# Will this change to a Trainium2 kernel pass its check?

The kernel runs 3 model parts in a row (loftr, wavlm, wan) on the 8 cores of one Trainium2 chip. It is written with Tile and Bass and kept as a source tree under src/, which a build step joins into one file. The check builds it, runs it in the instruction-level simulator with the race detector on, and compares the outputs with a reference. The source before the change passes.

## The change

~~~diff
--- a/src/common/attend.py
+++ b/src/common/attend.py
@@ -1,13 +1,14 @@
 from concourse import mybir
 from src.common import softmax
 BF16 = mybir.dt.bfloat16
-def weights(h, k, *, score, banks, p, pT, neg, total, turn_banks):
+def weights(h, k, *, score, banks, p, pT, neg, total, turn_banks, fill):
     nc, pe, act, dve = h.nc, h.pe, h.act, h.dve
     scored = []
     for b, bank in enumerate(banks):
         for i in range(2):
             ins = score(2 * b + i, bank[:, i * 256 : (i + 1) * 256])
         scored.append(pe.up(ins))
+    fill(3)
     done = {}
     exps = {}
     def maxima(b):
@@ -29,6 +30,8 @@
         view = bank[:, 0:384].bitcast(BF16)
         for i in range(3):
             pair = part * 3 + i
+            if pair in (2, 4):
+                fill(1)
             pe.wait(dve, ready[pair // 2])
             for rt in range(2):
                 at = (i * 2 + rt) * 128
--- a/src/schedule.py
+++ b/src/schedule.py
@@ -82,17 +82,16 @@
     wavlm.feed_forward(h, k, w)
     x.scatter(*((flat(w[f"w_parts{c}"]), flat(w[f"w_part{c}"])) for c in range(2)))
     y0.send(x, l["l_ynat"], w["w_parts1"][:, :, :, :])
-    wan.modulation(h, k, n, 1)
-    x.gather((n["n_modg1"][:, :].rearrange("p (r c) -> p r c", r=8), n["n_msend1"][:, :]))
     wan.rope_tables(h, k, n)
-    wan.keep_warm(h, k, 14)
+    wan.keep_warm(h, k, 8)
     with s.block(h, "stream_cq1", gate=w["w_parts1"]):
         wan_loads.square(s, n, ins, "cq", range(1, 2))
     wavlm.finish(h, k, w)
     wan.input_norm(h, k, n, w)
     x.gather((flat(n["n_ng"]), flat3(n["n_wn"])))
-    wan.spread_rest(h, n)
-    wan.keep_warm(h, k, 20)
+    wan.modulation(h, k, n, 1)
+    x.gather((n["n_modg1"][:, :].rearrange("p (r c) -> p r c", r=8), n["n_msend1"][:, :]))
+    wan.keep_warm(h, k, 10)
     with s.block(h, "stream_cq3", gate=n["n_ng"]):
         wan_loads.square(s, n, ins, "cq", range(2, 4))
         wan_loads.square(s, n, ins, "o", range(0, 2))
@@ -109,6 +108,7 @@
     wan.self_attention(h, k, n)
     x.scatter((flat(n["n_recv"]), flat(n["n_send"])))
     wan.keep_warm(h, k, 14)
+    wan.spread_rest(h, n)
     wan.zeros(h, n)
     wavlm.rows_out(h, k, w)
     with s.block(h, "stream_last", gate=n["n_recv"]):
--- a/src/wan/tokens.py
+++ b/src/wan/tokens.py
@@ -34,6 +34,7 @@
         h, banks=h.bank[2:4], w=quarters(t, "o"), x=mix, bias=t["n_bias"][:, 0, :], pick=k["pick64"],
         ready=[lambda: pe.wait(dve, mixB), lambda: None])
     pe.holds(*(t[f"n_wo{q}"] for q in range(4)), t["n_recv"], at=done[1])
+    filler(h, k, h.bank[5])(3)
     x2 = gated(h, t, banks=h.bank[2:4], done=done, gate=GATE1, base=lambda b: y, out="n_x2")
     counts = []
     for b in range(2):
@@ -56,6 +57,7 @@
             kk = 6 * b + i
             ins = nc.tensor.matmul(total, lhsT=k["ones"][:, :], rhs=t["n_sq"][:, kk, :], start=kk == 0, stop=kk == KT - 1)
     act.wait(pe, pe.up(ins))
+    filler(h, k, h.bank[0])(4)
     scale = norms.rsqrt(h, t["n_rs"][:, :], total, 1.0 / D, EPS, factor=math.log(SCALE))
     dve.wait(act, scale)
     rs = t["n_rs"][:, :].unsqueeze(1).unsqueeze(1).to_broadcast([128, 3, 2, N])
@@ -75,7 +77,8 @@
             )
         return ins
     done = attend.weights(
-        h, k, score=score, banks=h.bank[0:3], p=t["n_p2"], pT=t["n_pT2"], neg=t["n_neg"], total=t["n_tot"], turn_banks=h.bank[3:5]
+        h, k, score=score, banks=h.bank[0:3], p=t["n_p2"], pT=t["n_pT2"], neg=t["n_neg"], total=t["n_tot"], turn_banks=h.bank[3:5],
+        fill=filler(h, k, h.bank[7]),
     )
     for part in range(2):
         bank = h.bank[part]
--- a/src/wavlm/attend.py
+++ b/src/wavlm/attend.py
@@ -1,5 +1,6 @@
 from concourse import mybir
 from src.common import attend
+from src.common.warm import filler
 from src.wavlm.config import N
 BF16 = mybir.dt.bfloat16
 def window_attention(h, k, t):
@@ -12,6 +13,7 @@
         )
     done = attend.weights(
         h, k, score=score, banks=h.bank[0:3], p=t["w_p"], pT=t["w_pT"], neg=t["w_neg"], total=t["w_sum"], turn_banks=h.bank[3:5],
+        fill=filler(h, k, h.bank[7]),
     )
     for part in range(2):
         bank = h.bank[part]
--- a/src/wavlm/layer.py
+++ b/src/wavlm/layer.py
@@ -24,7 +24,7 @@
 def attention(h, k, t):
     with h.section("wavlm_attend"):
         attend.window_attention(h, k, t)
-        h.pe.holds(*_names(t, "kg", "qbd", "pos", "p", "vn", "pT"), k["ident"], k["flip"], *h.bank[0:5])
+        h.pe.holds(*_names(t, "kg", "qbd", "pos", "p", "vn", "pT"), k["ident"], k["flip"], *h.bank[0:5], h.bank[7])
         h.act.holds(*_names(t, "p", "pT", "neg", "sum", "mixT"), *h.bank[0:5])
         h.dve.holds(*_names(t, "p", "pT", "neg", "sum", "mixT"), *h.bank[0:5])
 def close_attention(h, k, t, src, view):
~~~

## Review

The change moves modulation, its gather and spread_rest in src/schedule.py and adds filler calls on banks 0, 5 and 7. How does src/schedule.py order the sections around the moved lines?

~~~text
$ cat -n src/schedule.py | sed -n '1,80p'
1	from src.common import consts
2	from src.common.arena import Arena, BF16
3	from src.common.exchange import ROWS, Exchange
4	from src.common.lanes import Hands, Lane
5	from src.common.root import Rows
6	from src.common.stream import Stream
7	from src.loftr import front as loftr_front
8	from src.loftr import layer as loftr
9	from src.loftr import plan as loftr_plan
10	from src.loftr.config import NA, NB
11	from src.wan import layer as wan
12	from src.wan import loads as wan_loads
13	from src.wan import plan as wan_plan
14	from src.wavlm import layer as wavlm
15	from src.wavlm import plan as wavlm_plan
16	from src.wavlm import qkv as wavlm_loads
17	from src.wavlm.exchange import window
18	def flat(t, pattern="p a b c -> p a (b c)"):
19	    return t[:, :, :, :].rearrange(pattern)
20	def flat3(t):
21	    return t[:, :, :].rearrange("p a b -> p (a b)")
22	def run(tc, ins, outs):
23	    nc = tc.nc
24	    arena = Arena(nc)
25	    h = Hands(tc)
26	    s = Stream(tc)
27	    x = Exchange(tc)
28	    s.small, s.rows, s.late, s.bias = (Lane(tc, None, n) for n in ("small", "rows", "late", "bias"))
29	    k = arena.plan(consts.ROWS)
30	    l, w, n = arena.plan(loftr_plan.ROWS), arena.plan(wavlm_plan.ROWS), arena.plan(wan_plan.ROWS)
31	    ins = {name: v[:] for name, v in ins.items()}
32	    ins["table"] = nc.inline_tensor(consts.table_data(), name="table_in")[:, :]
33	    ins["percore"] = nc.inline_tensor(consts.per_core_data().reshape(8 * 128, consts.PER_CORE), name="percore_in")[:, :]
34	    y0, y1 = Rows(nc, "y0_all", NA + NB, BF16), Rows(nc, "y1_all", NA, BF16)
35	    loftr.opening(h, s, k, l, ins)
36	    with s.block(h, "stream_loftr", small=[s.late, s.bias]):
37	        wan_loads.mem_rows(s, n, ins)
38	        wan_loads.cross_columns(s, n, ins)
39	        wan_loads.bias_rows(s.late, nc.sync, n, ins)
40	        for rows in (y0, y1):
41	            rows.clear(s.bias, nc.sync, k["zero"])
42	    wavlm.zeros(h, k, w)
43	    x.scatter((l["l_got"][:, :], l["l_send"][:, :]), pattern=ROWS)
44	    with s.block(h, "stream_loftr_o", gate=l["l_got"]):
45	        loftr_front.later_loads(s, l, ins, ("o",))
46	    loftr.queries(h, k, l)
47	    loftr.prefix(h, k, l)
48	    x.scatter((l["l_pab"][:, :], l["l_pre"][:, :]), pattern=ROWS)
49	    loftr.inside(h, k, l)
50	    wan.mem_columns(h, k, n)
51	    with s.block(h, "stream_wavlm", gate=l["l_pab"], small=[s.late, s.bias]):
52	        loftr_front.later_loads(s, l, ins, ("mup", "mdown"))
53	        wavlm_loads.bias_loads(s.bias, nc.sync, w, ins)
54	        wavlm_loads.loads(s, w, ins, ("k", "v", "q"))
55	        wavlm_loads.small_loads(h, s.late, nc.sync, k, w, ins)
56	        wan_loads.vector_rows(h, s.late, nc.sync, k["rows2"], ins)
57	    loftr.closing(h, k, l, n)
58	    loftr.feed_forward(h, k, l)
59	    wavlm.project(h, s, k, w, l["l_y"], l["l_y"][:, :, 0:NA])
60	    window(x, w)
61	    loftr.rows_out(h, k, l)
62	    wan.keep_warm(h, k, 16)
63	    with s.block(h, "stream_raw", gate=w["w_vn"]):
64	        wavlm_loads.loads(s, w, ins, ("o",))
65	        wan_loads.mod_columns(h, s, n, ins, 0)
66	        wavlm_loads.ffn_loads(s, w, ins)
67	        wan_loads.slot_columns(h, s, n, ins)
68	    wavlm.attention(h, k, w)
69	    wavlm.vector_table(h, k, w)
70	    wan.cond(h, k, n)
71	    wan.modulation(h, k, n, 0)
72	    x.gather((n["n_modg0"][:, :].rearrange("p (r c) -> p r c", r=8), n["n_msend0"][:, :]))
73	    wavlm.close_attention(h, k, w, l["l_y"], l["l_y"][:, :, 0:NA])
74	    x.gather(*((flat(w[f"w_xg{c}"]), flat3(w[f"w_nb{c}"])) for c in range(2)))
75	    wan.spread(h, k, n)
76	    wan.fold(h, n, range(0, 6))
77	    wan.keep_warm(h, k, 14)
78	    with s.block(h, "stream_mod", gate=w["w_xg1"], small=[s.late]):
79	        wan_loads.late_small(h, s.late, nc.sync, n, ins)
80	        wan_loads.mod_columns(h, s, n, ins, 1)
~~~

Lines 1 to 80 show modulation 0, its gather, spread and fold before stream_mod loads mod_columns 1 at line 80; the rest was not shown. What follows from line 80?

~~~text
$ cat -n src/schedule.py | sed -n '80,140p'
80	        wan_loads.mod_columns(h, s, n, ins, 1)
81	        wan_loads.square(s, n, ins, "cq", range(0, 1))
82	    wavlm.feed_forward(h, k, w)
83	    x.scatter(*((flat(w[f"w_parts{c}"]), flat(w[f"w_part{c}"])) for c in range(2)))
84	    y0.send(x, l["l_ynat"], w["w_parts1"][:, :, :, :])
85	    wan.modulation(h, k, n, 1)
86	    x.gather((n["n_modg1"][:, :].rearrange("p (r c) -> p r c", r=8), n["n_msend1"][:, :]))
87	    wan.rope_tables(h, k, n)
88	    wan.keep_warm(h, k, 14)
89	    with s.block(h, "stream_cq1", gate=w["w_parts1"]):
90	        wan_loads.square(s, n, ins, "cq", range(1, 2))
91	    wavlm.finish(h, k, w)
92	    wan.input_norm(h, k, n, w)
93	    x.gather((flat(n["n_ng"]), flat3(n["n_wn"])))
94	    wan.spread_rest(h, n)
95	    wan.keep_warm(h, k, 20)
96	    with s.block(h, "stream_cq3", gate=n["n_ng"]):
97	        wan_loads.square(s, n, ins, "cq", range(2, 4))
98	        wan_loads.square(s, n, ins, "o", range(0, 2))
99	    wan.queries_keys(h, k, n)
100	    x.gather((n["n_sg"][:, :], n["n_srow"][:, :]), pattern="R p f -> S (R p) f")
101	    x.after(n["n_sg"][:, :])
102	    x.gather((n["n_kv2g"][:, :, :, :, :].rearrange("p r t a c -> p r (t a c)"), flat3(n["n_kvs2"][:, :, :, :].rearrange("p t a c -> p t (a c)"))),
103	             stream="quiet")
104	    wan.values_rope(h, k, n)
105	    wan.keep_warm(h, k, 6, bank=5)
106	    x.settle("quiet")
107	    with s.block(h, "stream_co", gate=n["n_sg"]):
108	        wan_loads.square(s, n, ins, "o", range(2, 4))
109	    wan.self_attention(h, k, n)
110	    x.scatter((flat(n["n_recv"]), flat(n["n_send"])))
111	    wan.keep_warm(h, k, 14)
112	    wan.zeros(h, n)
113	    wavlm.rows_out(h, k, w)
114	    with s.block(h, "stream_last", gate=n["n_recv"]):
115	        wan_loads.square(s, n, ins, "co", range(0, 4))
116	    wan.token_stages(h, k, n, w)
117	    with s.block(h, "stream_ffn"):
118	        wan_loads.feed_forward(s, n, ins)
119	    x.gather(*((flat(n[f"n_hg{c}"]), flat3(n[f"n_h3{c}"])) for c in range(4)))
120	    y1.send(x, w["w_ynat"], n["n_hg3"][:, :, :, :])
121	    gate = nc.sync.keepalive_nop([nc.sync.lower_ap(n["n_hg3"][:, :, :, :])])
122	    with tc.issue_after(gate.ins):
123	        y0.store(nc.sync, outs[0][0 : 8 * NA, :], 0, NA)
124	        y0.store(nc.sync, outs[0][8 * NA :, :], NA, NB)
125	        y1.store(nc.sync, outs[1][:, :])
126	    wan.keep_warm(h, k, 12)
127	    x.settle_all()
128	    wan.feed_forward(h, k, n)
129	    x.scatter(*((flat(n[f"n_parts{c}"]), flat(n[f"n_part{c}"])) for c in range(4)))
130	    wan.finish(h, k, n)
131	    yall = [n[f"n_yall{b}"] for b in range(2)]
132	    x.direct([y[:, :, :] for y in yall], lambda rank: [(y[:, rank, :], n[f"n_ynat{b}"][:, :]) for b, y in enumerate(yall)],
133	             lambda rank: [0], "root")
134	    x.settle_all()
135	    for b, y in enumerate(yall):
136	        dst = outs[2][:, b * 768 : b * 768 + 768].rearrange("(r p) f -> p r f", p=NA)
137	        (nc.sync, nc.scalar)[b].dma_start(out=dst, in_=y[:, :, :])
~~~

The earlier lines show the schedule and do not show what a section declares. How do modulation, spread_rest, keep_warm and the other functions of the wan layer declare their holds?

~~~text
$ cat -n src/wan/layer.py | sed -n '1,80p'
1	from src.common import ffn
2	from src.common.lanes import GELU
3	from src.common.warm import warm
4	from src.wan import close, crosskv, mod, qkv, rope, selfatt, tokens
5	from src.wan.config import B_UP, KA, KB, KT, QA, QB, UP_ROWS, UP_TILES
6	def _names(t, *ns):
7	    return [t["n_" + n] for n in ns]
8	def cond(h, k, t):
9	    with h.section("wan_cond"):
10	        mod.silu(h, k, t)
11	        h.act.holds(t["n_mods"], k["vecs2"])
12	        h.dve.holds(*_names(t, "sc", "mods"), k["vecs2"])
13	def modulation(h, k, t, part):
14	    with h.section(f"wan_mod{part}"):
15	        mod.columns(h, k, t, h.bank[7], part)
16	        h.pe.holds(*_names(t, f"wmod{part}", "sc"), h.bank[7])
17	        h.dve.holds(t[f"n_msend{part}"], k["vecs2"], h.bank[7])
18	def keep_warm(h, k, count, bank=7):
19	    with h.section("warm"):
20	        warm(h, k, h.bank[bank], count)
21	        h.pe.holds(k["ident"], h.bank[bank])
22	def mem_columns(h, k, t):
23	    with h.section("wan_mem"):
24	        crosskv.turn_mem(h, k, t, h.bank[0:3])
25	        h.pe.holds(*_names(t, "mem", "memT"), k["ident"], *h.bank[0:3])
26	        h.act.holds(t["n_memT"], h.bank[1])
27	        h.dve.holds(t["n_memT"], h.bank[0], h.bank[2])
28	def spread(h, k, t):
29	    with h.section("wan_spread"):
30	        mod.slot_bias(h, k, t, h.bank[5], mod.spread(h, t, 0))
31	        h.pe.holds(*_names(t, "raw", "mod0"), h.bank[5])
32	        h.dve.holds(*_names(t, "mod0", "modg0", "mods", "bslot", "btmp"), k["vecs2"], k["percore"], h.bank[5])
33	def spread_rest(h, t):
34	    with h.section("wan_spread_rest"):
35	        mod.spread(h, t, 1)
36	        h.dve.holds(*_names(t, "modg1", "mods"))
37	def fold(h, t, rows):
38	    with h.section("wan_fold"):
39	        mod.fold(h, t, rows)
40	        h.act.holds(*_names(t, "raw", "mods", "junk32"))
41	        h.dve.holds(*_names(t, "raw", "mods", "wf", "junk32"))
42	def rope_tables(h, k, t):
43	    with h.section("wan_tables"):
44	        rope.tables(h, k, t, h.bank[4:6])
45	        h.pe.holds(t["n_dup"], k["ident"], *h.bank[4:6])
46	        h.act.holds(t["n_cs"], h.bank[5])
47	        h.dve.holds(*_names(t, "csn", "dup", "cs"), h.bank[4])
48	def input_norm(h, k, t, w):
49	    with h.section("wan_input"):
50	        close.input_norm(h, k, t, w, lambda i: None)
51	        h.pe.holds(w["w_y"], w["w_sq"], k["ones"], *h.bank[6:8])
52	        h.act.holds(w["w_c"], w["w_sq"], w["w_rs"], h.bank[7])
53	        h.dve.holds(w["w_y"], w["w_c"], w["w_rs"], t["n_wn"], *h.bank[6:8])
54	def queries_keys(h, k, t):
55	    with h.section("wan_qk"):
56	        qkv.project(h, k, t)
57	        h.pe.holds(*_names(t, "ng", "wf", "sqr"), k["cols"], *h.bank[0:6])
58	        h.act.holds(*_names(t, "sqr", "bslot"), *h.bank[0:6])
59	        h.dve.holds(*_names(t, "kq", "bslot"), k["vecs2"], *h.bank[0:6])
60	def values_rope(h, k, t):
61	    with h.section("wan_rope"):
62	        done = []
63	        for i, slot in enumerate((KA, KB, QA, QB)):
64	            done.append(rope.rotate(
65	                h, k, t, at=qkv.AT[slot], n=qkv.WIDTH[slot], bank=h.bank[i], buffer=i % 2, free=done[i - 2] if i > 1 else 0,
66	                table=512 if slot == QB else 0))
67	        qkv.values(h, t)
68	        h.pe.holds(*_names(t, "ng", "wf", "kq"), k["swap"], *h.bank[0:4], *h.bank[6:8])
69	        h.act.holds(t["n_v"], *h.bank[6:8])
70	        h.dve.holds(*_names(t, "v", "kq", "cs", "t1", "t2", "rot"), *h.bank[0:4], *h.bank[6:8])
71	def self_attention(h, k, t):
72	    with h.section("wan_selfatt"):
73	        keys, rq = selfatt.scales(h, k, t)
74	        selfatt.attention(h, k, t, keys, rq)
75	        h.pe.holds(*_names(t, "sg", "rot", "p", "v", "pT"), k["ones"], k["ident"], *h.bank)
76	        h.act.holds(*_names(t, "rk", "rq", "p", "neg", "tot", "pT", "send", "bslot"), *h.bank)
77	        h.dve.holds(*_names(t, "rk", "rq", "rot", "p", "neg", "tot", "pT", "send", "bslot"), k["percore"], *h.bank)
78	def zeros(h, t):
79	    with h.section("wan_zeros"):
80	        h.pool.up(h.nc.gpsimd.memset(t["n_q2p"][:, :, 1:3, :], 0.0))
~~~

The printed layer shows modulation 1 on bank 7. Hazard to check: filler on banks 5 and 0 overwriting live data. How does the token section use its banks?

~~~text
$ cat -n src/wan/tokens.py | sed -n '1,80p'
1	import math
2	from concourse import mybir
3	from src.common import attend, matmul, norms
4	from src.common.warm import filler
5	from src.wan.crosskv import pieces
6	from src.wan.config import D, EPS, GATE1, KT, N, SCALE, SCALE2, SHIFT2
7	ALU, ACT = mybir.AluOpType, mybir.ActivationFunctionType
8	def tiles(bank, n=N):
9	    return bank[:, 0 : 6 * n].rearrange("p (k n) -> p k n", n=n)
10	def quarters(t, name):
11	    return lambda k: t[f"n_w{name}{k // 3}"][:, k % 3, :]
12	def gated(h, t, *, banks, done, gate, base, out, at=0):
13	    nc, dve = h.nc, h.dve
14	    counts = []
15	    for b, bank in enumerate(banks):
16	        cols = slice(at + 6 * b, at + 6 * b + 6)
17	        dve.wait(h.pe, done[b])
18	        dve.then(nc.vector.tensor_tensor(
19	            t[out][:, cols, :], tiles(bank), t["n_mods"][:, gate + 6 * b : gate + 6 * b + 6].unsqueeze(2).to_broadcast([128, 6, N]), ALU.mult))
20	        counts.append(dve.up(nc.vector.tensor_tensor(t[out][:, cols, :], t[out][:, cols, :], base(b), ALU.add)))
21	    return counts
22	def halves(wait, counts):
23	    return [lambda c=c: wait(c) for c in counts]
24	def output(h, k, t, y, meanwhile):
25	    nc, pe, act, dve = h.nc, h.pe, h.act, h.dve
26	    recv = t["n_recv"]
27	    pairs = recv[:, :, :, :].rearrange("p (j e) a n -> p j e a n", e=2)
28	    mixB = dve.up(nc.vector.tensor_tensor(t["n_mixB"][:, :, :], pairs[:, :, 0, 1, :], pairs[:, :, 1, 1, :], ALU.add))
29	    meanwhile()
30	    def mix(head):
31	        j, i = divmod(head, 3)
32	        return t["n_mixB"][:, j, :] if i == 1 else recv[:, 2 * j + i // 2, 0, :]
33	    done = matmul.square(
34	        h, banks=h.bank[2:4], w=quarters(t, "o"), x=mix, bias=t["n_bias"][:, 0, :], pick=k["pick64"],
35	        ready=[lambda: pe.wait(dve, mixB), lambda: None])
36	    pe.holds(*(t[f"n_wo{q}"] for q in range(4)), t["n_recv"], at=done[1])
37	    x2 = gated(h, t, banks=h.bank[2:4], done=done, gate=GATE1, base=lambda b: y, out="n_x2")
38	    counts = []
39	    for b in range(2):
40	        act.wait(dve, x2[b])
41	        counts.append(act.up(nc.scalar.copy(t["n_x2b"][:, 6 * b : 6 * b + 6, :], t["n_x2"][:, 6 * b : 6 * b + 6, :])))
42	    return counts
43	def queries(h, k, t, x2b):
44	    nc, pe, act, dve = h.nc, h.pe, h.act, h.dve
45	    banks = h.bank[5:7]
46	    done = matmul.square(
47	        h, banks=banks, w=quarters(t, "cq"), x=t["n_x2b"], bias=t["n_bias"][:, 1, :], pick=k["pick64"],
48	        ready=halves(lambda c: pe.wait(act, c), x2b))
49	    pe.holds(*(t[f"n_wcq{q}"] for q in range(4)), at=done[1])
50	    total = h.bank[7][:, 0:N]
51	    for b, bank in enumerate(banks):
52	        act.wait(pe, done[b])
53	        sq = act.up(nc.scalar.activation(t["n_sq"][:, 6 * b : 6 * b + 6, :], tiles(bank), ACT.Square))
54	        pe.wait(act, sq)
55	        for i in range(6):
56	            kk = 6 * b + i
57	            ins = nc.tensor.matmul(total, lhsT=k["ones"][:, :], rhs=t["n_sq"][:, kk, :], start=kk == 0, stop=kk == KT - 1)
58	    act.wait(pe, pe.up(ins))
59	    scale = norms.rsqrt(h, t["n_rs"][:, :], total, 1.0 / D, EPS, factor=math.log(SCALE))
60	    dve.wait(act, scale)
61	    rs = t["n_rs"][:, :].unsqueeze(1).unsqueeze(1).to_broadcast([128, 3, 2, N])
62	    for b, bank in enumerate(banks):
63	        out = t["n_q2p"][:, 3 * b : 3 * b + 3, 0:4:3, :]
64	        ins = nc.vector.tensor_tensor(out, bank[:, 0:384].rearrange("p (a e n) -> p a e n", e=2, n=N), rs, ALU.mult)
65	    return dve.up(ins)
66	def cross(h, k, t, q):
67	    have = []
68	    nc, pe, act, dve = h.nc, h.pe, h.act, h.dve
69	    pe.wait(dve, q)
70	    def score(pair, out):
71	        for hh in range(2):
72	            ins = nc.tensor.matmul(
73	                out, lhsT=t["n_q2p"][:, pair, 2 * hh : 2 * hh + 2, :], rhs=t["n_k2T"][:, 2 * pair + hh, :],
74	                start=hh == 0, stop=hh == 1, skip_group_check=True,
75	            )
76	        return ins
77	    done = attend.weights(
78	        h, k, score=score, banks=h.bank[0:3], p=t["n_p2"], pT=t["n_pT2"], neg=t["n_neg"], total=t["n_tot"], turn_banks=h.bank[3:5]
79	    )
80	    for part in range(2):
~~~

The printed layer shows the first part of src/wan/layer.py and does not show the token section. What does token_stages hold for each engine and for which banks?

~~~text
$ cat -n src/wan/layer.py | sed -n '78,140p'
78	def zeros(h, t):
79	    with h.section("wan_zeros"):
80	        h.pool.up(h.nc.gpsimd.memset(t["n_q2p"][:, :, 1:3, :], 0.0))
81	        h.pool.holds(t["n_q2p"])
82	def token_stages(h, k, t, w):
83	    with h.section("wan_tokens"):
84	        x2b = tokens.output(h, k, t, w["w_y"][:, :, :], lambda: crosskv.normal_keys(h, k, t))
85	        crosskv.turn_keys(h, k, t, [h.bank[i] for i in (0, 1, 4)])
86	        q = tokens.queries(h, k, t, x2b)
87	        cmix = tokens.cross(h, k, t, q)
88	        x3b = tokens.cross_output(h, k, t, cmix)
89	        tokens.second_norm(h, k, t, x3b)
90	        h.table(GELU)
91	        h.pe.holds(*_names(t, "mixB", "bias", "x2b", "sq", "q2p", "k2T", "p2", "pT2", "kv2g", "cmix", "wco0", "wco1", "wco2", "wco3", "x3b"))
92	        h.pe.holds(k["pick64"], k["ones"], k["ident"], *h.bank)
93	        h.act.holds(*_names(t, "x2", "x2b", "sq", "rs", "p2", "neg", "tot", "pT2", "cmix", "x3", "x3b", "c", "n", "mods", "kv2g", "junk", "r2", "gg", "k2T"), *h.bank)
94	        h.dve.holds(*_names(t, "mixB", "x2", "mods", "q2p", "rs", "neg", "tot", "p2", "pT2", "cmix", "x3", "c", "n", "kv2g", "gg", "r2", "k2T"), w["w_y"], k["vecs2"], *h.bank)
95	def feed_forward(h, k, t):
96	    with h.section("wan_ffn"):
97	        bias = k["vecs2"][:, B_UP : B_UP + 5]
98	        x = _names(t, *(f"hg{c}" for c in range(4)))
99	        have = ffn.up(h, x=x, w=t["n_wup"], bias=bias, hid=t["n_hid"], tiles=UP_TILES, rows=UP_ROWS, banks=h.bank)
100	        h.pool.wait(h.act, have[0])
101	        for b in range(2):
102	            ins = h.nc.gpsimd.memset(t[f"n_yall{b}"][:, :, :], 0.0)
103	        h.pool.up(ins)
104	        h.pool.holds(*_names(t, "yall0", "yall1"))
105	        part = _names(t, *(f"part{c}" for c in range(4)))
106	        ffn.down(h, hid=t["n_hid"], w=t["n_wdown"], part=part, tiles=UP_TILES, rows=UP_ROWS, banks=h.bank, have=have, reuse=UP_TILES)
107	        h.pe.holds(*x, *_names(t, "wup", "wdown", "hid"), *h.bank)
108	        h.act.holds(t["n_hid"], k["vecs2"], *h.bank)
109	        h.dve.holds(*h.bank)
110	def finish(h, k, t):
111	    with h.section("wan_finish"):
112	        close.finish(h, k, t)
113	        h.pe.holds(*_names(t, "parts0", "parts1", "parts2", "parts3", "bias", "y"), k["pick64"], k["ident"], *h.bank[0:4])
114	        h.act.holds(*_names(t, "x2", "y"), *h.bank[0:4])
115	        h.dve.holds(*_names(t, "x2", "x3", "mods"), *h.bank[0:4])
~~~

The printed layer shows modulation calling mod.columns on bank 7 and spread_rest calling mod.spread. Which tiles do these write?

~~~text
$ cat -n src/wan/mod.py | sed -n '1,80p'
1	from concourse import bass, mybir
2	from src.common.consts import HALF
3	from src.wan.config import B_MOD, B_SLOT, COND, GATE1, SCALE1, SCALE2, SHIFT1
4	ALU, ACT = mybir.AluOpType, mybir.ActivationFunctionType
5	def silu(h, k, t):
6	    nc, act, dve = h.nc, h.act, h.dve
7	    cond = k["vecs2"][:, COND : COND + 12]
8	    e = t["n_mods"][:, 0:12]
9	    act.wait(dve, dve.up(nc.vector.tensor_scalar(e, cond, -1.0, 80.0, ALU.mult, ALU.min)))
10	    dve.wait(act, act.up(nc.scalar.activation(e, e, ACT.Exp)))
11	    dve.then(nc.vector.tensor_scalar(e, e, 1.0, None, ALU.add))
12	    dve.then(nc.vector.reciprocal(e, e))
13	    return dve.up(nc.vector.tensor_tensor(t["n_sc"][:, :], e, cond, ALU.mult))
14	def columns(h, k, t, bank, part):
15	    nc, pe, dve = h.nc, h.pe, h.dve
16	    first, count = (0, 3) if part == 0 else (3, 6)
17	    for n in range(count):
18	        for kk in range(12):
19	            ins = nc.tensor.matmul(
20	                bank[:, n : n + 1], lhsT=t[f"n_wmod{part}"][:, kk, n * 128 : n * 128 + 128], rhs=t["n_sc"][:, kk : kk + 1],
21	                start=kk == 0, stop=kk == 11,
22	            )
23	    dve.wait(pe, pe.up(ins))
24	    b = k["vecs2"][:, B_MOD + first : B_MOD + first + count]
25	    dve.up(nc.vector.tensor_tensor(t[f"n_msend{part}"][:, :], bank[:, 0:count], b, ALU.add))
26	def spread(h, t, part):
27	    nc, dve = h.nc, h.dve
28	    g, m = t[f"n_modg{part}"], t["n_mods"]
29	    first = 0 if part == 0 else GATE1
30	    scale = SCALE1 if part == 0 else SCALE2
31	    if part == 0:
32	        nc.vector.tensor_copy(t["n_mod0"][:, :], g[:, SHIFT1 : SHIFT1 + 12])
33	    dve.then(nc.vector.tensor_copy(m[:, first : first + g.shape[1]], g[:, :]))
34	    return dve.up(nc.vector.tensor_scalar(m[:, scale : scale + 12], g[:, scale - first : scale - first + 12], 1.0, None, ALU.add))
35	def slot_bias(h, k, t, bank, ready):
36	    nc, pe, dve = h.nc, h.pe, h.dve
37	    pe.wait(dve, ready)
38	    for i in range(6):
39	        for kk in range(12):
40	            ins = nc.tensor.matmul(
41	                bank[:, i : i + 1], lhsT=t["n_raw"][:, kk, i // 2, (i % 2) * 128 : (i % 2) * 128 + 128],
42	                rhs=t["n_mod0"][:, kk : kk + 1], start=kk == 0, stop=kk == 11,
43	            )
44	    dve.wait(pe, pe.up(ins))
45	    pair = bank[:, 0:6].rearrange("p (a e) -> p a e", e=2)
46	    out = t["n_bslot"][:, 0:6].rearrange("p (a e) -> p a e", e=2)
47	    tmp = t["n_btmp"][:, 0:6].rearrange("p (a e) -> p a e", e=2)
48	    mask = [k["percore"][:, HALF + i : HALF + i + 1] for i in range(2)]
49	    for slot in range(2):
50	        ins = nc.vector.tensor_scalar(tmp[:, :, slot], pair[:, :, 0], mask[slot], None, ALU.mult)
51	    dve.then(ins)
52	    for slot in range(2):
53	        ins = nc.vector.scalar_tensor_tensor(out[:, :, slot], pair[:, :, 1], mask[1 - slot], tmp[:, :, slot], ALU.mult, ALU.add)
54	    dve.then(ins)
55	    return dve.up(nc.vector.tensor_tensor(t["n_bslot"][:, 0:6], t["n_bslot"][:, 0:6], k["vecs2"][:, B_SLOT : B_SLOT + 6], ALU.add))
56	def fold(h, t, rows):
57	    nc, act, dve = h.nc, h.act, h.dve
58	    wf = t["n_wf"][:, :, :, :].rearrange("p k (a e) c -> p k a e c", e=2)
59	    halves = [h.me(e) % 2 for e in (nc.scalar, nc.vector)]
60	    done = []
61	    for kk in rows:
62	        for slot in range(2):
63	            at = [x * 128 if slot == 0 else (1 - x) * 128 for x in halves]
64	            low = t["n_raw"][:, 6 + kk, :, bass.ds(at[0], 128)]
65	            top = t["n_raw"][:, kk, :, bass.ds(at[1], 128)]
66	            tmp = t["n_junk32"][:, slot, :, :]
67	            if len(done) > 1:
68	                act.wait(dve, done[-2])
69	            have = act.up(nc.scalar.activation(tmp, low, ACT.Copy, scale=t["n_mods"][:, SCALE1 + 6 + kk : SCALE1 + 7 + kk]))
70	            dve.wait(act, have)
71	            done.append(dve.up(nc.vector.scalar_tensor_tensor(
72	                wf[:, kk, :, slot, :], top, t["n_mods"][:, SCALE1 + kk : SCALE1 + kk + 1], tmp, ALU.mult, ALU.add)))
~~~

mod.columns writes n_msend1 from bank 7, and spread part 1 writes n_mods from GATE1 on. Hazards: n_wmod1 and n_modg1 now live longer, n_msend1 is written later, and they may share memory with tiles loaded or written meanwhile. Which offsets does the wan plan give?

~~~text
$ cat -n src/wan/plan.py | sed -n '1,80p'
1	from src.common.arena import BF16, F32
2	ROWS = [
3	    ("n_wmod0", [128, 12, 384], BF16, "W1", 36864),
4	    ("n_wmod1", [128, 12, 768], BF16, "W1", 46080),
5	    *((f"n_wo{q}", [128, 3, 1536], BF16, "W1", 9216 * q) for q in range(4)),
6	    *((f"n_wcq{q}", [128, 3, 1536], BF16, "W1", 36864 + 9216 * q) for q in range(4)),
7	    *((f"n_wco{q}", [128, 3, 1536], BF16, "W2", 9216 * q) for q in range(4)),
8	    ("n_wup", [128, 12, 560], BF16, "W1", 0),
9	    ("n_wdown", [112, 5, 1536], BF16, "W1", 13440),
10	    *((f"n_hg{c}", [128, 8, 3, 64], BF16, "W1", 36864 + 3072 * c) for c in range(4)),
11	    *((f"n_part{c}", [128, 8, 3, 64], BF16, "W1", 49152 + 3072 * c) for c in range(4)),
12	    *((f"n_parts{c}", [128, 8, 3, 64], BF16, "W1", 61440 + 3072 * c) for c in range(4)),
13	    ("n_raw", [128, 12, 3, 256], BF16, "W1", 0),
14	    ("n_wckv", [128, 12, 384], BF16, "WM", 18432),
15	    ("n_wf", [128, 6, 6, 128], BF16, "WF", 0),
16	    ("n_mem", [128, 2, 1536], BF16, "W2", 36864),
17	    ("n_memT", [128, 12, 256], BF16, "W2", 27648),
18	    ("n_junk", [128, 1536], BF16, "AC", 33472),
19	    ("n_junk32", [128, 2, 3, 128], F32, "W2", 30720),
20	    ("n_kvs2", [128, 2, 2, 192], BF16, "WM", 12288),
21	    ("n_kv2g", [128, 8, 2, 2, 192], BF16, "WM", 0),
22	    ("n_k2T", [128, 12, 256], BF16, "WM", 12288),
23	    ("n_modg0", [128, 24], F32, "CK", 15456),
24	    ("n_modg1", [128, 48], F32, "CK", 15552),
25	    ("n_mods", [128, 72], F32, "CK", 15744),
26	    ("n_sc", [128, 12], BF16, "CK", 16032),
27	    ("n_mod0", [128, 12], BF16, "CK", 16064),
28	    ("n_bslot", [128, 8], F32, "CK", 16096),
29	    ("n_btmp", [128, 6], F32, "CK", 16320),
30	    ("n_msend0", [128, 3], F32, "CK", 16160),
31	    ("n_msend1", [128, 6], F32, "CK", 16192),
32	    ("n_gg", [128, 12], F32, "CK", 16224),
33	    ("n_r2", [128, 2], F32, "CK", 16288),
34	    ("n_bias", [12, 4, 128], BF16, "CK", 7264),
35	    ("n_bckv", [1, 384], BF16, "CK", 5152),
36	    ("n_wn", [128, 6, 64], BF16, "AC", 29888),
37	    ("n_ng", [128, 8, 6, 64], BF16, "W2", 18432),
38	    ("n_csn", [128, 12, 64], BF16, "W1", 64512),
39	    ("n_dup", [128, 12, 128], BF16, "W2", 24576),
40	    ("n_cs", [128, 2, 768], BF16, "WM", 24576),
41	    ("n_kq", [128, 1792], BF16, "AC", 0),
42	    ("n_rot", [128, 1792], BF16, "AC", 3584),
43	    ("n_sqr", [128, 2, 512], BF16, "AC", 7168),
44	    ("n_t1", [128, 2, 512], BF16, "AC", 9216),
45	    ("n_t2", [128, 2, 512], BF16, "AC", 33472),
46	    ("n_rk", [128, 512], F32, "AC", 11264),
47	    ("n_p", [128, 3, 512], BF16, "AC", 13312),
48	    ("n_v", [128, 4, 256], BF16, "AC", 16384),
49	    ("n_pT", [128, 4, 768], BF16, "WM", 18432),
50	    ("n_srow", [1, 1024], BF16, "AC", 25280),
51	    ("n_sg", [8, 1024], BF16, "AC", 31424),
52	    ("n_neg", [128, 6], F32, "AC", 23296),
53	    ("n_tot", [128, 6], F32, "AC", 23328),
54	    ("n_rq", [128, 6], F32, "AC", 23360),
55	    ("n_send", [128, 8, 2, 64], BF16, "AC", 18432),
56	    ("n_recv", [128, 8, 2, 64], BF16, "AC", 20480),
57	    ("n_mixB", [128, 4, 64], BF16, "AC", 22784),
58	    ("n_x2", [128, 12, 64], F32, "W2", 36864),
59	    ("n_x2b", [128, 12, 64], BF16, "W2", 39936),
60	    ("n_x3", [128, 12, 64], F32, "W2", 41472),
61	    ("n_x3b", [128, 12, 64], BF16, "W2", 44544),
62	    ("n_q2p", [128, 6, 4, 64], BF16, "AC", 0),
63	    ("n_p2", [128, 6, 256], BF16, "AC", 3072),
64	    ("n_pT2", [128, 12, 128], BF16, "AC", 6144),
65	    ("n_cmix", [128, 12, 64], BF16, "AC", 9216),
66	    ("n_c", [128, 12, 64], F32, "AC", 10752),
67	    ("n_sq", [128, 12, 64], BF16, "AC", 13824),
68	    ("n_n", [128, 12, 64], BF16, "AC", 15360),
69	    *((f"n_h3{c}", [128, 3, 64], BF16, "AC", 16896 + 384 * c) for c in range(4)),
70	    ("n_rs", [128, 64], F32, "AC", 22528),
71	    ("n_hid", [112, 5, 512], BF16, "WM", 18432),
72	    ("n_y", [128, 12, 64], BF16, "AC", 0),
73	    ("n_ynat0", [64, 768], BF16, "AC", 3072),
74	    ("n_ynat1", [64, 768], BF16, "AC", 4608),
75	    ("n_yall0", [64, 8, 768], BF16, "WM", 0),
76	    ("n_yall1", [64, 8, 768], BF16, "AC", 6144),
77	]
~~~

The layer lines show turn_keys given banks 0, 1 and 4, and the change puts a filler on bank 0 in queries before PE waits for q. Which engines read banks 0, 1 and 4 in crosskv, and what does PE await afterwards?

~~~text
$ cat -n src/wan/crosskv.py | sed -n '1,80p'
1	import math
2	from concourse import mybir
3	from src.common import norms
4	from src.wan.config import D, EPS, G_CK, G_CQ
5	ALU, ACT = mybir.AluOpType, mybir.ActivationFunctionType
6	BF16 = mybir.dt.bfloat16
7	def turn_mem(h, k, t, banks):
8	    nc, pe, act, dve = h.nc, h.pe, h.act, h.dve
9	    for b, bank in enumerate(banks):
10	        view = bank[:, :].bitcast(BF16)
11	        for i in range(4):
12	            for tt in range(2):
13	                at = i * 256 + tt * 128
14	                src = t["n_mem"][:, tt, (b * 4 + i) * 128 : (b * 4 + i) * 128 + 128]
15	                ins = nc.tensor.transpose(view[:, at : at + 128], src, k["ident"][:, :])
16	        turned = pe.up(ins)
17	        lane, copy = (act, nc.scalar.copy) if b % 2 else (dve, nc.vector.tensor_copy)
18	        lane.wait(pe, turned)
19	        have = lane.up(copy(t["n_memT"][:, b * 4 : b * 4 + 4, :], view.rearrange("p (k r) -> p k r", r=256)))
20	        pe.wait(lane, have)
21	def project(h, k, t, banks):
22	    nc, pe = h.nc, h.pe
23	    counts = []
24	    for tt, bank in enumerate(banks):
25	        out = bank[:, 0:384]
26	        nc.tensor.matmul(out, lhsT=k["ones"][0:1, :], rhs=t["n_bckv"][0:1, :], start=True, stop=False)
27	        for kk in range(12):
28	            ins = nc.tensor.matmul(out, lhsT=t["n_memT"][:, kk, tt * 128 : tt * 128 + 128], rhs=t["n_wckv"][:, kk, :], start=False, stop=kk == 11)
29	        counts.append(pe.up(ins))
30	    return counts
31	def store(h, t, banks, counts):
32	    nc, act, dve = h.nc, h.act, h.dve
33	    for tt, bank in enumerate(banks):
34	        lane, copy = (act, nc.scalar.copy) if tt else (dve, nc.vector.tensor_copy)
35	        lane.wait(h.pe, counts[tt])
36	        lane.holds(t["n_kvs2"], at=lane.up(copy(t["n_kvs2"][:, tt, :, :], bank[:, 0:384].rearrange("p (a c) -> p a c", a=2))))
37	def pieces(head):
38	    core, at = divmod(head * 128, 192)
39	    return [(core, at, 128, 0)] if at <= 64 else [(core, at, 64, 0), (core + 1, 0, 64, 64)]
40	def _rows(t, tt):
41	    return t["n_kv2g"][:, :, tt, 0, :]
42	def normal_keys(h, k, t):
43	    nc, act, dve = h.nc, h.act, h.dve
44	    vecs = k["vecs2"]
45	    nc.vector.tensor_tensor(t["n_gg"][:, :], vecs[:, G_CQ : G_CQ + 12], vecs[:, G_CK : G_CK + 12], ALU.mult)
46	    for tt in range(2):
47	        junk = t["n_junk"][:, :].rearrange("p (r c) -> p r c", r=8)
48	        act.then(nc.scalar.activation(junk, _rows(t, tt), ACT.Square, accum_out=t["n_r2"][:, tt : tt + 1]))
49	    dve.wait(act, norms.rsqrt(h, t["n_r2"][:, :], t["n_r2"][:, :], 1.0 / D, EPS))
50	    for tt in range(2):
51	        ins = nc.vector.tensor_scalar(_rows(t, tt), _rows(t, tt), t["n_r2"][:, tt : tt + 1], None, ALU.mult)
52	    dve.up(ins)
53	def turn_keys(h, k, t, banks):
54	    nc, pe, act, dve = h.nc, h.pe, h.act, h.dve
55	    pe.wait(dve, dve.n)
56	    act.wait(dve, dve.n)
57	    for b, bank in enumerate(banks):
58	        view = bank[:, :].bitcast(BF16)
59	        for i in range(4):
60	            head = b * 4 + i
61	            for tt in range(2):
62	                for core, c, width, row in pieces(head):
63	                    out = view[row : row + width, i * 256 + tt * 128 : i * 256 + tt * 128 + 128]
64	                    ins = nc.tensor.transpose(out, _rows(t, tt)[:, core, c : c + width], k["ident"][:, :])
65	        turned = pe.up(ins)
66	        lane = act if b % 2 else dve
67	        lane.wait(pe, turned)
68	        for i in range(4):
69	            head = b * 4 + i
70	            out, src, g = t["n_k2T"][:, head, :], view[:, i * 256 : i * 256 + 256], t["n_gg"][:, head : head + 1]
71	            if lane is act:
72	                ins = nc.scalar.activation(out, src, ACT.Copy, scale=g)
73	            else:
74	                ins = nc.vector.tensor_scalar(out, src, g, None, ALU.mult)
75	        lane.up(ins)
~~~

The plan puts n_wmod1 at W1 46080 with 12 x 768 x 2 = 18432 bytes and n_wcq1 at 36864 + 9216 = 46080, so they overlap; turn_keys also reads bank 0 on dve, with no PE wait after these copies in turn_keys itself. Which tile does square range(1, 2) load?

~~~text
$ cat -n src/wan/loads.py | sed -n '1,70p'
1	from concourse import bass
2	from src.common.stream import weight_view
3	from src.wan.config import B_MOD, B_SLOT, B_UP, COND, G_CK, G_CQ, G_SLOT
4	def slots(me):
5	    return (me // 2) * 3 + (me % 2) * 2, (me // 2) * 3 + 1
6	def vector_rows(h, lane, engine, rows, ins):
7	    lane.holds(rows)
8	    def up(dst, src):
9	        lane.up(engine.dma_start(out=dst, in_=src), 16)
10	    def lines(name):
11	        return ins["wan_" + name].rearrange("(n p) -> n p", p=128)
12	    up(rows[COND : COND + 12, :], ins["wan_cond"].rearrange("o (n p) -> (o n) p", p=128))
13	    me = h.me(engine)
14	    up(rows[B_MOD : B_MOD + 3, :], lines("b_mod")[bass.ds(me * 3, 3), :])
15	    up(rows[B_MOD + 3 : B_MOD + 9, :], lines("b_mod")[bass.ds(me * 6 + 24, 6), :])
16	    heads = slots(me)
17	    for i, name in enumerate(("b_q", "b_k", "b_v")):
18	        for j in range(2):
19	            up(rows[B_SLOT + 2 * i + j : B_SLOT + 2 * i + j + 1, :], lines(name)[bass.ds(heads[j], 1), :])
20	    for i, name in enumerate(("g_qn", "g_kn")):
21	        for j in range(2):
22	            up(rows[G_SLOT + 2 * i + j : G_SLOT + 2 * i + j + 1, :], lines(name)[bass.ds(heads[j], 1), :])
23	    up(rows[G_CQ : G_CQ + 12, :], lines("g_cqn"))
24	    up(rows[G_CK : G_CK + 12, :], lines("g_ckn"))
25	    up(rows[B_UP : B_UP + 5, 0:112], ins["wan_b_up"].rearrange("(n p) -> n p", p=112))
26	def mem_rows(s, t, ins):
27	    s.tiles(("n", "mem"), t["n_mem"], ins["wan_mem"])
28	def cross_columns(s, t, ins):
29	    for i, name in enumerate(("w_ck", "w_cv")):
30	        src = weight_view(ins["wan_" + name])
31	        for q in range(3):
32	            rows = slice(4 * q, 4 * q + 4)
33	            s.load(t["n_wckv"][:, rows, i * 192 : i * 192 + 192], src[:, rows, :], t["n_wckv"])
34	def mod_columns(h, s, t, ins, part):
35	    me = h.me(h.nc.sync)
36	    first, width = (me * 384, 384) if part == 0 else (me * 768 + 3072, 768)
37	    src = weight_view(ins["wan_w_mod"])
38	    for q in range(4):
39	        rows = slice(3 * q, 3 * q + 3)
40	        s.load(t[f"n_wmod{part}"][:, rows, :], src[:, rows, bass.ds(first, width)], t[f"n_wmod{part}"])
41	def slot_columns(h, s, t, ins):
42	    me = h.me(h.nc.sync)
43	    first = (me // 2) * 3 + me % 2
44	    for i, name in enumerate(("w_q", "w_k", "w_v")):
45	        for q in range(3):
46	            rows = slice(4 * q, 4 * q + 4)
47	            s.load(t["n_raw"][:, rows, i, :], weight_view(ins["wan_" + name])[:, rows, bass.ds(first * 128, 256)], t["n_raw"])
48	def square(s, t, ins, name, parts):
49	    for q in parts:
50	        s.tiles(("n", name), t[f"n_w{name}{q}"], ins["wan_w_" + name], range(3 * q, 3 * q + 3))
51	def feed_forward(s, t, ins):
52	    src = weight_view(ins["wan_w_up"])
53	    for q in range(4):
54	        rows = slice(3 * q, 3 * q + 3)
55	        s.load(t["n_wup"][:, rows, :], src[:, rows, :], t["n_wup"])
56	    src = ins["wan_w_down"].rearrange("(k p) n -> p k n", p=112)
57	    for q in range(5):
58	        s.load(t["n_wdown"][:, q, :], src[:, q, :], t["n_wdown"])
59	def bias_rows(lane, engine, t, ins):
60	    for i, name in enumerate(("b_ck", "b_cv")):
61	        lane.up(engine.dma_start(out=t["n_bckv"][0:1, i * 192 : i * 192 + 192], in_=ins["wan_" + name].unsqueeze(0)), 16)
62	    lane.holds(t["n_bckv"])
63	def late_small(h, lane, engine, t, ins):
64	    for i, name in enumerate(("b_o", "b_cq", "b_co", "b_down")):
65	        lane.up(engine.dma_start(out=t["n_bias"][:, i, :], in_=ins["wan_" + name].rearrange("(n p) -> n p", p=128)), 16)
66	    half = h.me(engine) % 2
67	    for i, name in enumerate(("cos", "sin")):
68	        src = ins["wan_" + name].rearrange("(a p) d -> p a d", p=128)
69	        lane.up(engine.dma_start(out=t["n_csn"][:, i * 6 : i * 6 + 4, :], in_=src), 16)
70	        lane.up(engine.dma_start(out=t["n_csn"][:, i * 6 + 4 : i * 6 + 6, :], in_=src[:, bass.ds(half * 2, 2), :]), 16)
~~~

The layer and plan show n_wmod1 read by PE and overlapped by n_wcq1, but not how a load is gated. What does Stream.block order before a load?

~~~text
$ cat -n src/common/stream.py | sed -n '1,45p'
1	from contextlib import contextmanager
2	from src.common.lanes import Lane
3	RING = 16
4	class Stream:
5	    def __init__(self, tc):
6	        self.tc = tc
7	        self.ring = [Lane(tc, tc.nc.sync, f"ring{i}") for i in range(RING)]
8	        self.turn = 0
9	        self.at = {}
10	    @contextmanager
11	    def block(self, h, name, gate=None, small=()):
12	        with h.section(name, [*self.ring, *small]):
13	            if gate is not None:
14	                sp = self.tc.nc.sync
15	                h.sp.up(sp.keepalive_nop([sp.lower_ap(gate[:])]))
16	                h.sp.holds(gate)
17	            yield
18	    def load(self, dst, src, holds, engine=None):
19	        lane = self.ring[self.turn % RING]
20	        self.turn += 1
21	        engine = engine or self.tc.nc.sync
22	        if lane.n:
23	            engine.wait_ge(lane.sem, lane.n)
24	        lane.up(engine.dma_start(out=dst, in_=src), 16)
25	        lane.holds(holds, at=lane.n)
26	        return lane, lane.n
27	    def tiles(self, key, dst, w, ks=None):
28	        src = weight_view(w)
29	        for i, k in enumerate(range(src.shape[1]) if ks is None else ks):
30	            self.at[(*key, k)] = self.load(dst[:, k if ks is None else i, :], src[:, k, :], dst)
31	def weight_view(w):
32	    return w.rearrange("(k p) n -> p k n", p=128)
~~~

square loads n_wcq1 in stream_cq1 before the moved modulation reads n_wmod1, while block accesses and holds its gate, and each load waits for its ring lane if that was used before in the section and holds the loaded tile. The plan shows the overlap of n_wmod1 and n_wcq1, but the library answer on raw placed tensors was not shown. Does any library file say that a read of bytes another tensor wrote last is an error?

~~~text
$ grep -rnE '(written|owned|overwritten) (by|through|with) (another|a different|other)|different tensor|other tensor|ReadBefore|[Uu]ninitialized (read|SBUF|memory|PSUM)|read.*(never|not) (been )?written' lib/concourse
(library or docs, not printed)
~~~

The library grep pointed to lib/concourse/bass_interp_rust.pyi line 462 on reads of unwritten bytes or of another tensor's. Under which setting does that check apply, and what does it raise?

~~~text
$ cat -n lib/concourse/bass_interp_rust.pyi | sed -n '446,482p'
(library or docs, not printed)
~~~

bass_interp_rust.pyi answered the question of setting: the check is on by default, may be off for runs that do not test their data values, and raises when a read meets bytes that nothing has written or that some other tensor wrote last. Does the simulator raise at the moved modulation, before the token section's bank 0 race?

## Verdict

1. The change moves modulation 1 from schedule.py line 85, ahead of stream_cq1 (lines 89-90), to after input_norm, behind it.
2. plan.py line 4 puts n_wmod1 in W1 from 46080 to 46080 + 12*768*2 = 64512. Line 6 puts n_wcq1 from 36864 + 9216 = 46080 to 46080 + 3*1536*2 = 55296.
3. Before, modulation read n_wmod1 first, and the load of n_wcq1 came later. Now stream_cq1 comes first: its gate is w_parts1, and loads.py line 50 writes n_wcq1.
4. mod.py line 20 then reads kk 0 to 5 from n_wcq1's bytes. The simulator's default read check raises on another tensor's bytes: a bad read.
5. Bank 0 filler: turn_keys copies bank 0 on dve (crosskv.py lines 66-75), while the PE waits shown in queries are for act counts. The wait on q comes later, in tokens.py line 69. This is likely a data race, but in a later section.
6. Bank 5 filler: turn_keys uses banks 0, 1, 4, and queries writes bank 5 on PE.
7. n_modg1 (CK 15552 to 15744) touches no printed CK tile. The bad read weighs most.

Forecast: bad read.

## The check

~~~text
tile_stack_loftr_wavlm_wan.py: 40 modules, 2064 lines
E   concourse.bass_interp.WorkerFailure: Worker process crashed during simulation: 1 (exit code 1), 2 (exit code 1), 3 (exit code 1), 4 (exit code 1), 5 (exit code 1), 6 (exit code 1), 7 (exit code 1), 8 (exit code 1)
E   Worker 1 raised RuntimeError: Attempt to read data for sbuf tensor timed_kernel/n_wmod1_185 (id: 98) accessed memory that's potentially conflicting with
E     - timed_kernel/n_wcq1_191 (debug: Some(OpDebugInfo(OpDebugInfoData { op_name: None, tensorizer_id: None, filename: Some("tile_stack_loftr_wavlm_wan.py"), lineno: Some(25), bass_funcname: Some("common_arena__Arena.place"), kernel_name: Some("test_tile_stack_loftr_wavlm_wan:timed_kernel"), 
E    [len(self.mem_ids) = 191]
E   caused by RuntimeError: in instruction I-3757: OpDebugInfo(OpDebugInfoData { op_name: None, tensorizer_id: None, filename: Some("tile_stack_loftr_wavlm_wan.py"), lineno: Some(1154), bass_funcname: Some("wan_mod__columns"), kernel_name: Some("test_tile_stack_loftr_wavlm_wan:timed_kernel"), 
E   (The other workers' errors are in this exception's `raised`, and on stderr.)
1 failed
~~~

## Finding the cause

The run raised the bad read of n_wmod1 over n_wcq1 at instruction I-3757 in wan_mod columns, before the token section was reported. How do the stream blocks and the moved modulation stand in the changed schedule, and which block after modulation could take the load?

~~~text
$ cat -n src/schedule.py | sed -n '76,118p'
76	    wan.fold(h, n, range(0, 6))
77	    wan.keep_warm(h, k, 14)
78	    with s.block(h, "stream_mod", gate=w["w_xg1"], small=[s.late]):
79	        wan_loads.late_small(h, s.late, nc.sync, n, ins)
80	        wan_loads.mod_columns(h, s, n, ins, 1)
81	        wan_loads.square(s, n, ins, "cq", range(0, 1))
82	    wavlm.feed_forward(h, k, w)
83	    x.scatter(*((flat(w[f"w_parts{c}"]), flat(w[f"w_part{c}"])) for c in range(2)))
84	    y0.send(x, l["l_ynat"], w["w_parts1"][:, :, :, :])
85	    wan.rope_tables(h, k, n)
86	    wan.keep_warm(h, k, 8)
87	    with s.block(h, "stream_cq1", gate=w["w_parts1"]):
88	        wan_loads.square(s, n, ins, "cq", range(1, 2))
89	    wavlm.finish(h, k, w)
90	    wan.input_norm(h, k, n, w)
91	    x.gather((flat(n["n_ng"]), flat3(n["n_wn"])))
92	    wan.modulation(h, k, n, 1)
93	    x.gather((n["n_modg1"][:, :].rearrange("p (r c) -> p r c", r=8), n["n_msend1"][:, :]))
94	    wan.keep_warm(h, k, 10)
95	    with s.block(h, "stream_cq3", gate=n["n_ng"]):
96	        wan_loads.square(s, n, ins, "cq", range(2, 4))
97	        wan_loads.square(s, n, ins, "o", range(0, 2))
98	    wan.queries_keys(h, k, n)
99	    x.gather((n["n_sg"][:, :], n["n_srow"][:, :]), pattern="R p f -> S (R p) f")
100	    x.after(n["n_sg"][:, :])
101	    x.gather((n["n_kv2g"][:, :, :, :, :].rearrange("p r t a c -> p r (t a c)"), flat3(n["n_kvs2"][:, :, :, :].rearrange("p t a c -> p t (a c)"))),
102	             stream="quiet")
103	    wan.values_rope(h, k, n)
104	    wan.keep_warm(h, k, 6, bank=5)
105	    x.settle("quiet")
106	    with s.block(h, "stream_co", gate=n["n_sg"]):
107	        wan_loads.square(s, n, ins, "o", range(2, 4))
108	    wan.self_attention(h, k, n)
109	    x.scatter((flat(n["n_recv"]), flat(n["n_send"])))
110	    wan.keep_warm(h, k, 14)
111	    wan.spread_rest(h, n)
112	    wan.zeros(h, n)
113	    wavlm.rows_out(h, k, w)
114	    with s.block(h, "stream_last", gate=n["n_recv"]):
115	        wan_loads.square(s, n, ins, "co", range(0, 4))
116	    wan.token_stages(h, k, n, w)
117	    with s.block(h, "stream_ffn"):
118	        wan_loads.feed_forward(s, n, ins)
~~~

The plan printed the offsets of n_wcq1, and stream.py showed a ring of 16 lanes on which a load waits if its lane was used before in the section. Where are n_wcq tiles and the stream's recorded loads read, so that a later load of n_wcq1 is known to come before them?

~~~text
$ grep -rnE 'wcq|"cq"|s\.at|\.at\[|parts1|n_ng|"ng"' src
src/wan/tokens.py:48:        h, banks=banks, w=quarters(t, "cq"), x=t["n_x2b"], bias=t["n_bias"][:, 1, :], pick=k["pick64"],
src/wan/tokens.py:50:    pe.holds(*(t[f"n_wcq{q}"] for q in range(4)), at=done[1])
src/wan/layer.py:57:        h.pe.holds(*_names(t, "ng", "wf", "sqr"), k["cols"], *h.bank[0:6])
src/wan/layer.py:68:        h.pe.holds(*_names(t, "ng", "wf", "kq"), k["swap"], *h.bank[0:4], *h.bank[6:8])
src/wan/layer.py:113:        h.pe.holds(*_names(t, "parts0", "parts1", "parts2", "parts3", "bias", "y"), k["pick64"], k["ident"], *h.bank[0:4])
src/wan/plan.py:6:    *((f"n_wcq{q}", [128, 3, 1536], BF16, "W1", 36864 + 9216 * q) for q in range(4)),
src/wan/plan.py:37:    ("n_ng", [128, 8, 6, 64], BF16, "W2", 18432),
src/wan/qkv.py:8:    ng, wf = t["n_ng"], t["n_wf"]
src/wan/qkv.py:60:                    out, lhsT=t["n_ng"][:, r, kk, :], rhs=t["n_wf"][:, kk, VA : VA + 2, :], start=kk == 0, stop=kk == 5,
src/wavlm/layer.py:52:        h.pe.holds(*_names(t, "parts0", "parts1", "bias", "x2b", "sq"), k["pick64"], k["ident"], k["ones"], *used)
src/wavlm/close.py:31:    done = ffn.fold(h, k, parts=[t["w_parts0"], t["w_parts1"]], bias=t["w_bias"][:, 4, :], bank=bank)
src/schedule.py:81:        wan_loads.square(s, n, ins, "cq", range(0, 1))
src/schedule.py:84:    y0.send(x, l["l_ynat"], w["w_parts1"][:, :, :, :])
src/schedule.py:87:    with s.block(h, "stream_cq1", gate=w["w_parts1"]):
src/schedule.py:88:        wan_loads.square(s, n, ins, "cq", range(1, 2))
src/schedule.py:91:    x.gather((flat(n["n_ng"]), flat3(n["n_wn"])))
src/schedule.py:95:    with s.block(h, "stream_cq3", gate=n["n_ng"]):
src/schedule.py:96:        wan_loads.square(s, n, ins, "cq", range(2, 4))
src/common/stream.py:30:            self.at[(*key, k)] = self.load(dst[:, k if ks is None else i, :], src[:, k, :], dst)
src/loftr/layer.py:18:        h.dve.wait(*s.at["eye"])
src/loftr/layer.py:21:        h.pool.wait(*s.at["eye"])
src/loftr/layer.py:24:            h.pool.wait(*s.at[name])
src/loftr/front.py:14:    s.at["eye"] = s.load(k["eye"][:, :], ins["table"][:, 0:128], k["eye"])
src/loftr/front.py:15:    s.at["percore"] = s.load(k["percore"][:, :], ins["percore"][bass.ds(me * 128, 128), :], k["percore"])
src/loftr/front.py:19:            s.at["table"] = s.load(k["table"][:, :], ins["table"][:, 128:], k["table"])
src/loftr/front.py:66:            h.pe.wait(*s.at["l", name, kk])
~~~

The bank 0 filler in queries is still open. How does the changed token section order the filler against the dve copies of turn_keys?

~~~text
$ cat -n src/wan/tokens.py | sed -n '43,122p'
43	    return counts
44	def queries(h, k, t, x2b):
45	    nc, pe, act, dve = h.nc, h.pe, h.act, h.dve
46	    banks = h.bank[5:7]
47	    done = matmul.square(
48	        h, banks=banks, w=quarters(t, "cq"), x=t["n_x2b"], bias=t["n_bias"][:, 1, :], pick=k["pick64"],
49	        ready=halves(lambda c: pe.wait(act, c), x2b))
50	    pe.holds(*(t[f"n_wcq{q}"] for q in range(4)), at=done[1])
51	    total = h.bank[7][:, 0:N]
52	    for b, bank in enumerate(banks):
53	        act.wait(pe, done[b])
54	        sq = act.up(nc.scalar.activation(t["n_sq"][:, 6 * b : 6 * b + 6, :], tiles(bank), ACT.Square))
55	        pe.wait(act, sq)
56	        for i in range(6):
57	            kk = 6 * b + i
58	            ins = nc.tensor.matmul(total, lhsT=k["ones"][:, :], rhs=t["n_sq"][:, kk, :], start=kk == 0, stop=kk == KT - 1)
59	    act.wait(pe, pe.up(ins))
60	    filler(h, k, h.bank[0])(4)
61	    scale = norms.rsqrt(h, t["n_rs"][:, :], total, 1.0 / D, EPS, factor=math.log(SCALE))
62	    dve.wait(act, scale)
63	    rs = t["n_rs"][:, :].unsqueeze(1).unsqueeze(1).to_broadcast([128, 3, 2, N])
64	    for b, bank in enumerate(banks):
65	        out = t["n_q2p"][:, 3 * b : 3 * b + 3, 0:4:3, :]
66	        ins = nc.vector.tensor_tensor(out, bank[:, 0:384].rearrange("p (a e n) -> p a e n", e=2, n=N), rs, ALU.mult)
67	    return dve.up(ins)
68	def cross(h, k, t, q):
69	    have = []
70	    nc, pe, act, dve = h.nc, h.pe, h.act, h.dve
71	    pe.wait(dve, q)
72	    def score(pair, out):
73	        for hh in range(2):
74	            ins = nc.tensor.matmul(
75	                out, lhsT=t["n_q2p"][:, pair, 2 * hh : 2 * hh + 2, :], rhs=t["n_k2T"][:, 2 * pair + hh, :],
76	                start=hh == 0, stop=hh == 1, skip_group_check=True,
77	            )
78	        return ins
79	    done = attend.weights(
80	        h, k, score=score, banks=h.bank[0:3], p=t["n_p2"], pT=t["n_pT2"], neg=t["n_neg"], total=t["n_tot"], turn_banks=h.bank[3:5],
81	        fill=filler(h, k, h.bank[7]),
82	    )
83	    for part in range(2):
84	        bank = h.bank[part]
85	        pe.wait(*done[part])
86	        for i in range(6):
87	            head = part * 6 + i
88	            for rt in range(2):
89	                q = t["n_pT2"][:, (head // 2) * 2 + rt, (head % 2) * N : (head % 2) * N + N]
90	                for core, c, width, row in pieces(head):
91	                    ins = nc.tensor.matmul(
92	                        bank[row : row + width, i * N : i * N + N], lhsT=t["n_kv2g"][:, core, rt, 1, c : c + width], rhs=q,
93	                        start=rt == 0, stop=rt == 1, skip_group_check=True,
94	                    )
95	        mixed = pe.up(ins)
96	        lane, copy = (act, nc.scalar.copy) if part else (dve, nc.vector.tensor_copy)
97	        lane.wait(pe, mixed)
98	        have.append((lane, lane.up(copy(t["n_cmix"][:, part * 6 : part * 6 + 6, :], tiles(bank)))))
99	    return have
100	def cross_output(h, k, t, cmix):
101	    nc, pe, act, dve = h.nc, h.pe, h.act, h.dve
102	    done = matmul.square(
103	        h, banks=h.bank[2:4], w=quarters(t, "co"), x=t["n_cmix"], bias=t["n_bias"][:, 2, :], pick=k["pick64"],
104	        ready=halves(lambda c: pe.wait(*c), cmix))
105	    x3b = []
106	    for b in range(2):
107	        cols = slice(6 * b, 6 * b + 6)
108	        dve.wait(pe, done[b])
109	        x3 = dve.up(nc.vector.tensor_tensor(t["n_x3"][:, cols, :], tiles(h.bank[2 + b]), t["n_x2"][:, cols, :], ALU.add))
110	        act.wait(dve, x3)
111	        x3b.append(act.up(nc.scalar.copy(t["n_x3b"][:, cols, :], t["n_x3"][:, cols, :])))
112	    return x3b
113	def second_norm(h, k, t, x3b):
114	    norms.center_and_scale(
115	        h, x=t["n_x3"][:, :, :], xb=t["n_x3b"], ready=lambda i: i % 6 or h.pe.wait(h.act, x3b[i // 6]), ones=k["ones"][:, :],
116	        banks=(h.bank[6], h.bank[7]), c=t["n_c"][:, :, :], sq=t["n_sq"][:, :, :], rs=t["n_rs"][:, :],
117	        out=t["n_n"][:, :, :], kt=KT, n=N, eps=EPS, fill=filler(h, k, h.bank[5]), gaps=(5, 8),
118	    )
119	    return norms.gain_and_bias(
120	        h, x=t["n_n"], out=None, gain=t["n_mods"][:, SCALE2 : SCALE2 + 12], bias=t["n_mods"][:, SHIFT2 : SHIFT2 + 12], kt=KT,
121	        chunks=[t[f"n_h3{c}"] for c in range(4)])
~~~

The listing showed stream_cq1 at lines 87-88, ahead of modulation 1 at line 92, and stream_cq3 behind it; the grep over src shows tokens.py line 48 taking the cq quarters as PE weights. It showed no other use of stream_cq1. Does loading n_wcq1 in stream_cq3 remove the bad read, and what is reported next?

The message names a read of n_wmod1 in wan_mod columns that meets bytes last written through n_wcq1. plan.py places n_wmod1 in W1 at 46080 to 64512 and n_wcq1 at 46080 to 55296. The change moved wan.modulation(h, k, n, 1) to schedule.py line 92, behind stream_cq1 at lines 87-88, which loads n_wcq1. The bytes of n_wcq1 are those of kk 0 to 5 of n_wmod1, and the message shows that PE reads after the load wrote there. The cure keeps modulation behind the n_ng gather, where the change put it, and loads n_wcq1 with n_wcq2 and n_wcq3 in stream_cq3, traced after modulation. That block then makes 3*3 + 2*3 = 15 loads on a ring of 16. The readers of the cq quarters are in the token section, far behind.

~~~diff
--- a/src/schedule.py
+++ b/src/schedule.py
@@ -84,8 +84,6 @@
     y0.send(x, l["l_ynat"], w["w_parts1"][:, :, :, :])
     wan.rope_tables(h, k, n)
     wan.keep_warm(h, k, 8)
-    with s.block(h, "stream_cq1", gate=w["w_parts1"]):
-        wan_loads.square(s, n, ins, "cq", range(1, 2))
     wavlm.finish(h, k, w)
     wan.input_norm(h, k, n, w)
     x.gather((flat(n["n_ng"]), flat3(n["n_wn"])))
@@ -93,7 +91,7 @@
     x.gather((n["n_modg1"][:, :].rearrange("p (r c) -> p r c", r=8), n["n_msend1"][:, :]))
     wan.keep_warm(h, k, 10)
     with s.block(h, "stream_cq3", gate=n["n_ng"]):
-        wan_loads.square(s, n, ins, "cq", range(2, 4))
+        wan_loads.square(s, n, ins, "cq", range(1, 4))
         wan_loads.square(s, n, ins, "o", range(0, 2))
     wan.queries_keys(h, k, n)
     x.gather((n["n_sg"][:, :], n["n_srow"][:, :]), pattern="R p f -> S (R p) f")
~~~

The bad read of n_wmod1 should go away. The run then likely reaches the token section and fails there with a data race on bank 0: the filler at tokens.py line 60 writes it on PE while the dve copies of turn_keys from bank 0 are not awaited.

~~~text
tile_stack_loftr_wavlm_wan.py: 40 modules, 2062 lines
E   concourse.bass_interp.WorkerRaceCondition: Worker process crashed during simulation: 1 (exit code 1), 2 (exit code 1), 3 (exit code 1), 4 (exit code 1), 5 (exit code 1), 6 (exit code 1), 7 (exit code 1), 8 (exit code 1)
E   Worker 1 raised bass_rust.PsumBankConflict: PSUM bank conflict (core 0): PE WRITE(bank0) and the earlier DVE READ(bank0) both use PSUM bank 0, partitions 0-31, and nothing orders them: the earlier instruction is DVE instruction #170 and engine PE is only synchronized with DVE instructions through #166. Two engines may not access one 2048-byte PSUM bank within the same 32-partition quadrant at the same time, reads included and whether or not their bytes overlap (here partitions 0-127 on DVE and 0-127 on PE): the bank is one single-ported RAM per partition and the hardware does not arbitrate. On trn2 the NEFF runs to completion and NRT reports TRAINIUM_NC_ERROR_TYPE_PSUM_COLLISION (NRT_EXEC_COMPLETED_WITH_ERR, code 1004), a colliding read can return corrupted data and a colliding Activation or DVE write is mostly dropped; measured for every pairing of a PE write, an Activation read or write and a DVE read or write in one block, clean across quadrants and across banks. Order the two with a semaphore wait, or put them on different banks. (neuron-cc's scheduler fences such pairs, in a
E   Prior Instruction I-4489 : DVE TensorScalarPtr out=[dt.bfloat16@timed_kernel/n_k2T_221_set+768:[[3072, 128], [1, 256]]] in=[dt.bfloat16@bank0_set+768:[[1024, 128], [1, 256]], dt.float32@timed_kernel/n_gg_231_set+3:[[12, 128], [1, 1]]] op0=AluOpType.mult reverse0=False op1=AluOpType.bypass reverse1=False apply_transpose=False is_tensor_scalar_addr=False is_scalar_tensor_tensor=False is_tensor_tensor_scan=False negate_second_output=False  update:S[dve]++1 layer=timed_kernel
E   Current Instruction I-4689 :  PE Matmult out=[dt.float32@bank0_set:[[512, 128], [1, 512]]] in=[dt.bfloat16@timed_kernel/ident_94_set:[[128, 128], [0, 4], [1, 128]], dt.bfloat16@timed_kernel/ident_94_set:[[128, 128], [1, 128]]] start_tensor_calc=True stop_tensor_calc=True tile_size=(128, 128) tile_position=(0, 0)  layer=timed_kernel
E   Prior READ AP: PhysicalAccessPattern(ap=[[1024, 128], [1, 256]], offset=768, dtype=dt.bfloat16, dynamic_ap_info=None, memref='bank0', memsetref='bank0_set', shape_register=None, bass_ap=None)
E   Current WRITE AP: PhysicalAccessPattern(ap=[[512, 128], [1, 512]], offset=0, dtype=dt.float32, dynamic_ap_info=None, memref='bank0', memsetref='bank0_set', shape_register=None, bass_ap=None)
E   Prior Instruction Traceback:
E     File "test_sim_stack_loftr_wavlm_wan.py", line 1161, in test_tile_stack_loftr_wavlm_wan
E       _rtest()
E     File "test_sim_stack_loftr_wavlm_wan.py", line 867, in test_tile_stack_loftr_wavlm_wan
E       _ret = tile_stack_loftr_wavlm_wan_kernel(tc, ins, outs)
E     File "src/main.py:17, in tile_stack_loftr_wavlm_wan_kernel
E       schedule__run(tc, ins, outs)
E     File "src/schedule.py:114, in schedule__run
E       wan_layer__token_stages(h, k, n, w)
E     File "src/wan/layer.py:85, in wan_layer__token_stages
E       wan_crosskv__turn_keys(h, k, t, [h.bank[i] for i in (0, 1, 4)])
E     File "src/wan/crosskv.py:74, in wan_crosskv__turn_keys
E       ins = nc.vector.tensor_scalar(out, src, g, None, wan_crosskv__ALU.mult)
E   Current Instruction Traceback:
E     File "test_sim_stack_loftr_wavlm_wan.py", line 1161, in test_tile_stack_loftr_wavlm_wan
E       _rtest()
E     File "test_sim_stack_loftr_wavlm_wan.py", line 867, in test_tile_stack_loftr_wavlm_wan
E       _ret = tile_stack_loftr_wavlm_wan_kernel(tc, ins, outs)
E     File "src/main.py:17, in tile_stack_loftr_wavlm_wan_kernel
E       schedule__run(tc, ins, outs)
E     File "src/schedule.py:114, in schedule__run
E       wan_layer__token_stages(h, k, n, w)
E     File "src/wan/layer.py:86, in wan_layer__token_stages
E       q = wan_tokens__queries(h, k, t, x2b)
E     File "src/wan/tokens.py:60, in wan_tokens__queries
E       common_warm__filler(h, k, h.bank[0])(4)
E     File "src/common/warm.py:9, in fill
E       common_warm__warm(h, k, bank, count)
E     File "src/common/warm.py:4, in common_warm__warm
E       ins = h.nc.tensor.matmul(bank[:, :], lhsT=k["ident"][:, :], rhs=rhs, start=True, stop=True)
E   (The other workers' errors are in this exception's `raised`, and on stderr.)
1 failed
~~~

The bad read was gone, and the next report was a PSUM conflict on bank 0: PE at tokens.py line 60 was synchronized with DVE only through #166, while #170 reads the bank. The last reader of bank 3 before line 60 is gated, on dve, and x2b covers its reads. Does the run pass with that filler on bank 3?

The message names a conflict on PSUM bank 0 between PE's filler matmul at tokens.py line 60 and the earlier DVE copy of turn_keys at crosskv.py line 74. PE had waited for DVE only through #166, and #170 is the copy. In queries PE waits for act alone: x2b and sq. Neither orders the later dve copies; the wait for q stands in cross at line 71. The added filler line set it off. On bank 3, gated reads on dve, act waits for each of these reads before its x2b copy, and PE waits for both x2b counts in square before line 60. turn_keys is given banks 0, 1 and 4, and PE next writes bank 3 in attend.weights. The filler keeps its place and count.

~~~diff
--- a/src/wan/tokens.py
+++ b/src/wan/tokens.py
@@ -57,7 +57,7 @@
             kk = 6 * b + i
             ins = nc.tensor.matmul(total, lhsT=k["ones"][:, :], rhs=t["n_sq"][:, kk, :], start=kk == 0, stop=kk == KT - 1)
     act.wait(pe, pe.up(ins))
-    filler(h, k, h.bank[0])(4)
+    filler(h, k, h.bank[3])(4)
     scale = norms.rsqrt(h, t["n_rs"][:, :], total, 1.0 / D, EPS, factor=math.log(SCALE))
     dve.wait(act, scale)
     rs = t["n_rs"][:, :].unsqueeze(1).unsqueeze(1).to_broadcast([128, 3, 2, N])
~~~

The bank 0 conflict should go away, and PE has waited through x2b for the dve reads of bank 3 before the filler. The check then likely passes; a further conflict behind the token queries is possible but not seen in the lines read.

~~~text
tile_stack_loftr_wavlm_wan.py: 40 modules, 2062 lines
Relative error of output 0 in the simulator: 3.018e-03
Relative error of output 1 in the simulator: 8.437e-03
Relative error of output 2 in the simulator: 8.076e-03
1 passed
~~~

The fix was run again with one part left out at a time (lines of the changed kernel):
- src/schedule.py:87: needed; without it: E   concourse.bass_interp.WorkerFailure: Worker process crashed during simulation: 1 (exit code 1), 2 (exit code 1), 3 (exit code 1), 4 (exit code 1), 5 (exit code 1), 6 (exit code 1), 7 (exit code 1)
- src/schedule.py:96: needed; without it: E   concourse.bass_interp.WorkerFailure: Worker process crashed during simulation: 1 (exit code 1), 2 (exit code 1), 3 (exit code 1), 4 (exit code 1), 5 (exit code 1), 6 (exit code 1), 7 (exit code 1)
- src/wan/tokens.py:60: needed; without it: E   concourse.bass_interp.WorkerRaceCondition: Worker process crashed during simulation: 1 (exit code 1), 2 (exit code 1), 3 (exit code 1), 4 (exit code 1), 5 (exit code 1), 6 (exit code 1), 7 (exit c

## Why

src/wan/plan.py places n_wmod1 in W1 at 46080 to 64512 and n_wcq1 at 46080 to 55296. The change traced modulation 1 behind stream_cq1 in src/schedule.py, so PE in mod.py read n_wmod1 where n_wcq1 had been loaded; the first run names both tiles. With n_wcq1 loaded in stream_cq3, behind modulation, that message was gone. The next run showed a second fault: the added filler in src/wan/tokens.py wrote PSUM bank 0 on PE with nothing ordering it after a DVE read of that bank in turn_keys. With the filler on bank 3 the kernel passed; leaving out any one of the three edits made it fail.

To carry away: in these runs the modulation read of n_wmod1 failed when traced behind the load of n_wcq1, and held when traced ahead of it.

Read before the verdict: src/schedule.py:1-80, src/schedule.py:80-140, src/wan/layer.py:1-80, src/wan/tokens.py:1-80, src/wan/layer.py:78-140, src/wan/mod.py:1-80, src/wan/plan.py:1-80, src/wan/crosskv.py:1-80, src/wan/loads.py:1-70, src/common/stream.py:1-45, lib/concourse/bass_interp_rust.pyi:446-482.
